# Will this change to a Trainium2 kernel pass its check?

The kernel runs 3 model parts in a row (gte, moonl, ernie) on the 8 cores of one Trainium2 chip. It is written with Tile and Bass and kept as a source tree under src/, which a build step joins into one file. The check builds it, runs it in the instruction-level simulator with the race detector on, and compares the outputs with a reference. The source before the change passes.

## The change

~~~diff
--- a/src/common/exchange.py
+++ b/src/common/exchange.py
@@ -1,12 +1,11 @@
 ALL = [list(range(8))]
-def send(tc, pieces, out):
-    with tc.collective(replica_groups=ALL, shared_outs=[out], sems=1) as cc:
-        total = 0
-        for dst, src, form, pattern in pieces:
-            total += cc.remote_dma_broadcast_einops(dst, src, remote_sem=cc.sems[0], **{form: pattern})
-        cc.wait_inc(cc.sems[0], total, acquire=[out])
-def gather(tc, out, mine):
-    send(tc, [(out, mine, "repeat", "R p f -> S p R f")], out)
-def scatter(tc, out, mine):
-    send(tc, [(out, mine, "rearrange", "R p S f -> S p R f")], out)
+def opened(tc, landing, sems):
+    return tc.collective(replica_groups=ALL, shared_outs=landing, sems=sems)
+def send(cc, sem, out, mine, form, pattern):
+    n = cc.remote_dma_broadcast_einops(out, mine, remote_sem=cc.sems[sem], **{form: pattern})
+    cc.wait_inc(cc.sems[sem], n, acquire=[out])
+def gather(cc, sem, out, mine):
+    send(cc, sem, out, mine, "repeat", "R p f -> S p R f")
+def scatter(cc, sem, out, mine):
+    send(cc, sem, out, mine, "rearrange", "R p S f -> S p R f")
 
--- a/src/moonl/plan.py
+++ b/src/moonl/plan.py
@@ -11,18 +11,18 @@
     p.up = a.at("w1", 22016, "moonl_up", [128, 8, 352])
     p.down = a.at("w1", 27648, "moonl_down", [128, 3, 1024])
     p.wo = a.at("w0", 0, "moonl_wo", [128, 8, 1024])
-    p.cs = a.at("act", 35840, "moonl_cs", [128, 2, 4, 16])
-    p.cs8 = a.at("act", 36096, "moonl_cs8", [128, 2, 4, 128])
-    p.cos = a.at("act", 38144, "moonl_cos", [128, 512])
-    p.sin = a.at("act", 39168, "moonl_sin", [128, 512])
-    p.own_cs = a.at("act", 40192, "moonl_own_cs", [64, 2, 16])
-    p.own_cs4 = a.at("act", 40256, "moonl_own_cs4", [64, 2, 64])
-    p.own_cos = a.at("act", 40512, "moonl_own_cos", [64, 64])
-    p.own_sin = a.at("act", 40640, "moonl_own_sin", [64, 64])
+    p.cs = a.at("act", 38400, "moonl_cs", [128, 2, 4, 16])
+    p.cs8 = a.at("act", 38656, "moonl_cs8", [128, 2, 4, 128])
+    p.cos = a.at("act", 40704, "moonl_cos", [128, 512])
+    p.sin = a.at("act", 41728, "moonl_sin", [128, 512])
+    p.own_cs = a.at("act", 42752, "moonl_own_cs", [64, 2, 16])
+    p.own_cs4 = a.at("act", 42816, "moonl_own_cs4", [64, 2, 64])
+    p.own_cos = a.at("act", 43072, "moonl_own_cos", [64, 64])
+    p.own_sin = a.at("act", 43200, "moonl_own_sin", [64, 64])
     p.sq = a.at("act", 22336, "moonl_sq", [128, 8, 64])
     p.r = a.at("act", 23360, "moonl_r", [128, 64], F32)
     p.h = a.at("act", 23616, "moonl_h", [128, 8, 64])
-    p.lk = a.at("act", 24640, "moonl_lk", [128, 3, 64])
+    p.lk = a.at("act", 43328, "moonl_lk", [128, 3, 64])
     p.kt_own = [a.at("act", 25024 + 256 * i, f"moonl_kt_own{i}", [32, 64], F32) for i in range(2)]
     p.h_all = a.at("rx", 16384, "moonl_h_all", [128, 8, 512])
     p.lk_all = a.at("rx", 24576, "moonl_lk_all", [128, 3, 512])
--- a/src/schedule.py
+++ b/src/schedule.py
@@ -25,8 +25,12 @@
 def run(tc, ins, outs):
     nc = tc.nc
     a, s = Arena(nc), sems.alloc(tc)
-    c, g = consts.place(a), gte_plan.place(a)
-    y0_dram = nc.dram_tensor("y0_gathered", [8, 80, 768], BF)
+    c, g, m, e = consts.place(a), gte_plan.place(a), moonl_plan.place(a), ernie_plan.place(a)
+    y0_dram, y1_dram = nc.dram_tensor("y0_gathered", [8, 80, 768], BF), nc.dram_tensor("y1_gathered", [8, 64, 1024], BF)
+    landing = [t[:] for t in (*g.mix, g.x1_all, g.y_all, y0_dram, m.h_all, m.lk_all, m.mix, m.h2_all, m.y_all, y1_dram, e.x_all, e.z_all, e.y_all)]
+    with tc.manual_schedule(), exchange.opened(tc, landing, 14) as cc:
+        program(tc, nc, ins, outs, cc, a, s, c, g, m, e, y0_dram, y1_dram)
+def program(tc, nc, ins, outs, cc, a, s, c, g, m, e, y0_dram, y1_dram):
     pid = nc.sync.partition_id()
     gte_rows.run(tc, nc, c, g, a, s, ins, nc.vector.partition_id())
     consts.build(nc, c)
@@ -34,59 +38,56 @@
     gte_mix.load_weights(nc, g, ins)
     gte_ffn.load_weights(nc, g, ins)
     gte_project.run(tc, nc, c, g, a, s)
+    moonl_load.load_weights(nc, m, ins)
+    moonl_load.load_ffn_weights(nc, m, ins)
+    ernie_load.load_angles(nc, e, ins)
     consts.vector_columns(nc, c, a.bank_bf(7))
     gte_attend.run(nc, c, g, a)
-    exchange.send(tc, [(g.mix[i][:], g.mix_send[i][:], "rearrange", "R p S i -> S p R i") for i in range(1)], g.mix[0][:])
-    exchange.send(tc, [(g.mix[1][:], g.mix_send[1][:], "rearrange", "R p S i -> S p R i")], g.mix[1][:])
+    for i in range(2):
+        exchange.scatter(cc, i, g.mix[i][:], g.mix_send[i][:])
     gte_mix.run(nc, c, g, a)
-    exchange.gather(tc, g.x1_all[:], g.x1[:].rearrange("p m r -> p (m r)"))
+    exchange.gather(cc, 2, g.x1_all[:], g.x1[:].rearrange("p m r -> p (m r)"))
+    moonl_load.load_mix_weights(nc, m, ins)
+    moonl_load.load_angles(nc, m, ins, pid)
     gte_ffn.run(nc, g, a)
-    exchange.scatter(tc, g.y_all[:], g.y_send[:])
-    gte_finish.run(nc, c, g, a)
-    gte_finish.rows(nc, c, g, a)
-    exchange.send(tc, [(y0_dram[:], g.y0_rows[:], "repeat", "R p f -> S R p f")], y0_dram[:])
-    gte_finish.store(nc, y0_dram, outs[0])
-    m = moonl_plan.place(a)
-    y1_dram = nc.dram_tensor("y1_gathered", [8, 64, 1024], BF)
-    moonl_load.load_angles(nc, m, ins, pid)
-    moonl_load.load_weights(nc, m, ins)
-    moonl_load.load_mix_weights(nc, m, ins)
-    moonl_load.load_ffn_weights(nc, m, ins)
+    exchange.scatter(cc, 3, g.y_all[:], g.y_send[:])
     moonl_load.pack(nc, m)
     moonl_load.spread_angles(nc, m)
     moonl_load.turn_angles(nc, c, m, a)
     nc.gpsimd.memset(m.lk[:], 0.0)
+    gte_finish.run(nc, c, g, a)
     moonl_enter.normed(nc, c, m, a, g.y0)
-    exchange.gather(tc, m.h_all[:], m.h[:].rearrange("p k i -> p (k i)"))
+    exchange.gather(cc, 4, m.h_all[:], m.h[:].rearrange("p k i -> p (k i)"))
     moonl_enter.latents(nc, c, m, a)
-    exchange.send(tc, [(m.lk_all[:].rearrange("p k (r i) -> p k r i", r=8), m.lk[:], "repeat", "R p k i -> S p k R i")], m.lk_all[:])
+    exchange.send(cc, 5, m.lk_all[:].rearrange("p k (r i) -> p k r i", r=8), m.lk[:], "repeat", "R p k i -> S p k R i")
+    gte_finish.rows(nc, c, g, a)
+    exchange.send(cc, 6, y0_dram[:], g.y0_rows[:], "repeat", "R p f -> S R p f")
+    ernie_load.load_weights(nc, e, ins)
+    ernie_load.load_ffn_weights(nc, e, ins)
     moonl_project.run(nc, m, a)
     moonl_attend.run(nc, c, m, a)
-    exchange.scatter(tc, m.mix[:], m.mix_send[:])
-    moonl_mix.run(nc, c, m, a, g.y0)
-    exchange.gather(tc, m.h2_all[:], m.h2[:].rearrange("p k i -> p (k i)"))
-    moonl_ffn.run(nc, m, a)
-    exchange.scatter(tc, m.y_all[:], m.y_send[:])
-    moonl_finish.run(nc, c, m, a)
-    moonl_finish.rows(nc, c, m, a)
-    exchange.send(tc, [(y1_dram[:], m.y1_rows[:], "repeat", "R p f -> S R p f")], y1_dram[:])
-    nc.sync.dma_start(out=outs[1][:].rearrange("(r p) f -> r p f", r=8), in_=y1_dram[:])
-    e = ernie_plan.place(a)
-    ernie_load.load_angles(nc, e, ins)
-    ernie_load.load_weights(nc, e, ins)
-    ernie_load.load_ffn_weights(nc, e, ins)
+    exchange.scatter(cc, 7, m.mix[:], m.mix_send[:])
+    gte_finish.store(nc, y0_dram, outs[0])
     ernie_load.load_values(nc, e, ins)
     ernie_load.build_turn(nc, c, e, a.bank_bf(7))
+    moonl_mix.run(nc, c, m, a, g.y0)
+    exchange.gather(cc, 8, m.h2_all[:], m.h2[:].rearrange("p k i -> p (k i)"))
+    moonl_ffn.run(nc, m, a)
+    exchange.scatter(cc, 9, m.y_all[:], m.y_send[:])
     ernie_load.turn_keys(nc, c, e, a, ins)
+    moonl_finish.run(nc, c, m, a)
     ernie_enter.slices(nc, e, m.y1)
-    exchange.scatter(tc, e.x_all[:], e.x_send[:])
+    exchange.scatter(cc, 10, e.x_all[:], e.x_send[:])
+    moonl_finish.rows(nc, c, m, a)
     ernie_enter.normed(nc, c, e, a)
     ernie_enter.project(nc, c, e, a)
+    exchange.send(cc, 11, y1_dram[:], m.y1_rows[:], "repeat", "R p f -> S R p f")
     ernie_attend.run(nc, c, e, a)
     ernie_mix.part(nc, c, e, a)
-    exchange.gather(tc, e.z_all[:], e.z_part[:])
+    exchange.gather(cc, 12, e.z_all[:], e.z_part[:])
+    nc.sync.dma_start(out=outs[1][:].rearrange("(r p) f -> r p f", r=8), in_=y1_dram[:])
     ernie_mix.normed(nc, c, e, a)
     ernie_ffn.run(nc, e, a)
-    exchange.gather(tc, e.y_all[:], e.y_part[:])
+    exchange.gather(cc, 13, e.y_all[:], e.y_part[:])
     ernie_finish.run(nc, c, e, a, outs[2])
 
~~~

## Review

The diff moves moonl and ernie weight loads ahead of gte work and moves nine tiles on the region act. Which offsets, shapes and regions do the three plan files named in the diff's place calls give, so that tiles sharing bytes can be listed?

~~~text
$ grep -rnE 'a\.at\(|a\.bank|def at|Arena|alias' src
src/gte/mix.py:10:    z = a.bank(2)[:, 0:480].rearrange("p (m r) -> p m r", m=6)
src/gte/mix.py:11:    nc.tensor.matmul(a.bank(2)[:, 0:480], c.ident[:], p.xown[:].rearrange("p k i -> p (k i)"), start=True, stop=False, skip_group_check=True)
src/gte/mix.py:17:    stat = [a.bank(3)[:, 0:80], a.bank(4)[:, 0:80]]
src/gte/project.py:11:            out = a.bank(first + n)[:, 0:320]
src/gte/project.py:23:    return a.bank((6, 6, 7, 7, 3)[j])[:, 256 * (j % 2) : 256 * (j % 2) + 192]
src/gte/project.py:28:        plain, swapped, third = (a.bank(first + n)[:, 0:320] for n in range(3))
src/gte/project.py:46:        src = a.bank((6, 7, 3)[j // 2])[:, 0 : 256 * n].rearrange("p (j n) -> p j n", j=n)[:, :, 0:192].rearrange("p j (h e) -> p j h e", h=3)
src/gte/rows.py:31:        bank = a.bank_bf(t)[:, 0:768].rearrange("p (k n) -> p k n", k=6)
src/gte/rows.py:44:        bank = a.bank_bf(5 + i)[:, 0:640]
src/gte/rows.py:62:    packed, cols, order = s.dve[1], a.bank(7), ((BIAS, p.brow[:]), (WK, p.wk[:]), (WQ, p.wq[:]))
src/gte/plan.py:5:    p.wq = a.at("w0", 0, "gte_wq", [128, 6, 384])
src/gte/plan.py:6:    p.wk = a.at("w0", 4608, "gte_wk", [128, 6, 384])
src/gte/plan.py:7:    p.wv = a.at("w0", 9216, "gte_wv", [128, 6, 192])
src/gte/plan.py:8:    p.wo_a = a.at("w0", 11520, "gte_wo_a", [128, 4, 768])
src/gte/plan.py:9:    p.wo_b = a.at("w0", 17664, "gte_wo_b", [64, 4, 768])
src/gte/plan.py:10:    p.gate = a.at("w0", 23808, "gte_gate", [128, 6, 384])
src/gte/plan.py:11:    p.up = a.at("w0", 28416, "gte_up", [128, 6, 384])
src/gte/plan.py:12:    p.down = a.at("w0", 33024, "gte_down", [128, 3, 768])
src/gte/plan.py:13:    p.rows = a.at("kv", 0, "gte_rows", [128, 5, 768])
src/gte/plan.py:14:    p.cs = a.at("kv", 7680, "gte_cs", [128, 2, 5, 32])
src/gte/plan.py:15:    p.cs4 = a.at("kv", 8320, "gte_cs4", [128, 2, 5, 128])
src/gte/plan.py:16:    p.xt = a.at("kv", 10880, "gte_xt", [128, 6, 640])
src/gte/plan.py:17:    p.xq = a.at("kv", 18560, "gte_xq", [128, 6, 320])
src/gte/plan.py:18:    p.cst = a.at("kv", 22400, "gte_cst", [128, 2, 640])
src/gte/plan.py:19:    p.csq = a.at("kv", 24960, "gte_csq", [128, 2, 320])
src/gte/plan.py:20:    p.qt = a.at("kv", 26240, "gte_qt", [128, 2, 320])
src/gte/plan.py:21:    p.kt = a.at("kv", 27520, "gte_kt", [128, 2, 640])
src/gte/plan.py:22:    p.va = a.at("kv", 30080, "gte_va", [128, 5, 3, 128])
src/gte/plan.py:23:    p.t = [a.at("kv", 33920 + 1280 * i, f"gte_t{i}", [128, 320], F32) for i in range(4)]
src/gte/plan.py:24:    p.brow = a.at("kv", 39040, "gte_brow", [1, 2, 384])
src/gte/plan.py:25:    p.bv = a.at("kv", 40576, "gte_bv", [1, 192])
src/gte/plan.py:26:    p.bcol = a.at("kv", 40960, "gte_bcol", [128, 6], F32)
src/gte/plan.py:27:    p.xown = a.at("kv", 40992, "gte_xown", [128, 6, 80])
src/gte/plan.py:28:    p.pt = [a.at("act", 3200 * i, f"gte_pt{i}", [128, 5, 320]) for i in range(3)]
src/gte/plan.py:29:    p.diag = [a.at("act", 17792 + 640 * i, f"gte_diag{i}", [128, 320]) for i in range(3)]
src/gte/plan.py:30:    p.negm = a.at("act", 19712, "gte_negm", [128, 16], F32)
src/gte/plan.py:31:    p.rec = a.at("act", 19776, "gte_rec", [64, 320], F32)
src/gte/plan.py:32:    p.mix_send = [a.at("act", 21056, "gte_mix_send0", [128, 8, 40]), a.at("act", 21696, "gte_mix_send1", [64, 8, 40])]
src/gte/plan.py:33:    p.mix = [a.at("rx", 27648, "gte_mix0", [128, 8, 40]), a.at("rx", 28288, "gte_mix1", [64, 8, 40])]
src/gte/plan.py:34:    p.zb = a.at("act", 22336, "gte_zb", [128, 6, 80])
(193 lines in all)
~~~

The result gave gte tiles only as far as gte_zb at act 22336, since it stopped at 40 lines; moonl and ernie placements were not shown. From the diff's hunk in src/moonl/plan.py: which bytes of w0, w1, act, kv and rx does each moonl tile take, so that the early loads can be set against gte_wo_a, gte_wo_b, gte_gate and the rest?

~~~text
$ cat -n src/moonl/plan.py | sed -n '1,60p'
1	from types import SimpleNamespace
2	from src.common.arena import BF, F32
3	def place(a):
4	    p = SimpleNamespace()
5	    p.wq = a.at("w1", 0, "moonl_wq", [128, 8, 192])
6	    p.wq4 = a.at("w1", 3072, "moonl_wq4", [128, 8, 256])
7	    p.wkv = a.at("w1", 7168, "moonl_wkv", [128, 8, 320])
8	    p.lift = a.at("w1", 12288, "moonl_lift", [128, 2, 256])
9	    p.lift4 = a.at("w1", 13312, "moonl_lift4", [128, 2, 256])
10	    p.gate = a.at("w1", 16384, "moonl_gate", [128, 8, 352])
11	    p.up = a.at("w1", 22016, "moonl_up", [128, 8, 352])
12	    p.down = a.at("w1", 27648, "moonl_down", [128, 3, 1024])
13	    p.wo = a.at("w0", 0, "moonl_wo", [128, 8, 1024])
14	    p.cs = a.at("act", 35840, "moonl_cs", [128, 2, 4, 16])
15	    p.cs8 = a.at("act", 36096, "moonl_cs8", [128, 2, 4, 128])
16	    p.cos = a.at("act", 38144, "moonl_cos", [128, 512])
17	    p.sin = a.at("act", 39168, "moonl_sin", [128, 512])
18	    p.own_cs = a.at("act", 40192, "moonl_own_cs", [64, 2, 16])
19	    p.own_cs4 = a.at("act", 40256, "moonl_own_cs4", [64, 2, 64])
20	    p.own_cos = a.at("act", 40512, "moonl_own_cos", [64, 64])
21	    p.own_sin = a.at("act", 40640, "moonl_own_sin", [64, 64])
22	    p.sq = a.at("act", 22336, "moonl_sq", [128, 8, 64])
23	    p.r = a.at("act", 23360, "moonl_r", [128, 64], F32)
24	    p.h = a.at("act", 23616, "moonl_h", [128, 8, 64])
25	    p.lk = a.at("act", 24640, "moonl_lk", [128, 3, 64])
26	    p.kt_own = [a.at("act", 25024 + 256 * i, f"moonl_kt_own{i}", [32, 64], F32) for i in range(2)]
27	    p.h_all = a.at("rx", 16384, "moonl_h_all", [128, 8, 512])
28	    p.lk_all = a.at("rx", 24576, "moonl_lk_all", [128, 3, 512])
29	    p.qt = [a.at("act", 1024 * h, f"moonl_qt{h}", [96, 512]) for h in range(2)]
30	    p.kt = [a.at("act", 2048 + 1024 * h, f"moonl_kt{h}", [96, 512]) for h in range(2)]
31	    p.t = [a.at("act", 4096 + 2048 * i, f"moonl_t{i}", [64, 512], F32) for i in range(2)]
32	    p.va = a.at("act", 8192, "moonl_va", [128, 4, 2, 128])
33	    p.pt = [a.at("act", 10240 + 2560 * h, f"moonl_pt{h}", [128, 1280]) for h in range(2)]
34	    p.diag = [a.at("act", 15360 + 1024 * h, f"moonl_diag{h}", [128, 512]) for h in range(2)]
35	    p.negm = a.at("act", 17408, "moonl_negm", [128, 8], F32)
36	    p.rec = a.at("act", 17440, "moonl_rec", [64, 512], F32)
37	    p.mix_send = a.at("act", 19488, "moonl_mix_send", [128, 8, 64])
38	    p.mix = a.at("rx", 27648, "moonl_mix", [128, 8, 64])
39	    p.z = a.at("act", 25536, "moonl_z", [128, 8, 64], F32)
40	    p.h2 = a.at("act", 27584, "moonl_h2", [128, 8, 64])
41	    p.h2_all = a.at("rx", 0, "moonl_h2_all", [128, 8, 512])
42	    p.act = [a.at("act", 28608 + 2048 * i, f"moonl_act{i}", [128, 512], F32) for i in range(2)]
43	    p.hid = a.at("act", 32704, "moonl_hid", [128, 3, 512])
44	    p.y_send = a.at("act", 0, "moonl_y_send", [128, 8, 512])
45	    p.y_all = a.at("rx", 8192, "moonl_y_all", [128, 8, 512])
46	    p.y1 = a.at("act", 20512, "moonl_y1", [128, 8, 64])
47	    p.y1_rows = a.at("act", 40768, "moonl_y1_rows", [64, 1024])
48	    return p
~~~

The gte placements on act after gte_zb at 22336 remain unread, because the first result stopped at 40 of 193 lines. From gte_zb at src/gte/plan.py:34: where do the later gte tiles lie, in particular those on act near 24640, 38400 and 43328, and which tiles of rx do they take?

~~~text
$ cat -n src/gte/plan.py | sed -n '34,70p'
34	    p.zb = a.at("act", 22336, "gte_zb", [128, 6, 80])
35	    p.c = a.at("act", 23296, "gte_c", [128, 6, 80], F32)
36	    p.sq = a.at("act", 25216, "gte_sq", [128, 6, 80])
37	    p.r = a.at("act", 26176, "gte_r", [128, 80], F32)
38	    p.n = a.at("act", 26496, "gte_n", [128, 6, 80], F32)
39	    p.x1 = a.at("act", 28416, "gte_x1", [128, 6, 80])
40	    p.y0 = a.at("act", 29376, "gte_y0", [128, 6, 80])
41	    p.y0_rows = a.at("act", 30336, "gte_y0_rows", [80, 768])
42	    p.x1_all = a.at("rx", 0, "gte_x1_all", [128, 8, 480])
43	    p.act = [a.at("act", 31872 + 1280 * i, f"gte_act{i}", [128, 320], F32) for i in range(2)]
44	    p.hid = a.at("act", 34432, "gte_hid", [128, 3, 640])
45	    p.y_send = a.at("act", 0, "gte_y_send", [128, 8, 480])
46	    p.y_all = a.at("rx", 8192, "gte_y_all", [128, 8, 480])
47	    return p
~~~

Ernie placements have not been shown by any result so far. From ernie_plan.place in the diff's hunk of src/schedule.py: which bytes of w0, w1, kv, act and rx do the ernie tiles take, now that ernie loads start while gte and moonl tiles still live?

~~~text
$ cat -n src/ernie/plan.py | sed -n '1,60p'
1	from types import SimpleNamespace
2	from src.common.arena import BF, F32
3	def place(a):
4	    p = SimpleNamespace()
5	    p.wq = a.at("w0", 16384, "ernie_wq", [128, 8, 1024])
6	    p.wk = a.at("w0", 32768, "ernie_wk", [128, 8, 128])
7	    p.wv = a.at("w0", 34816, "ernie_wv", [128, 8, 128])
8	    p.wo = a.at("w1", 0, "ernie_wo", [128, 8, 1024])
9	    p.gate = a.at("w2", 0, "ernie_gate", [128, 8, 384])
10	    p.up = a.at("w2", 6144, "ernie_up", [128, 8, 384])
11	    p.down = a.at("w2", 12288, "ernie_down", [128, 3, 1024])
12	    p.v = a.at("kv", 0, "ernie_v", [128, 6, 11, 128])
13	    p.kt = a.at("kv", 16896, "ernie_kt", [128, 6, 1408])
14	    p.k = [a.at("kv", 33792 + 2816 * i, f"ernie_k{i}", [128, 11, 128]) for i in range(3)]
15	    p.x_send = a.at("act", 8192, "ernie_x_send", [128, 8, 48])
16	    p.x_all = a.at("rx", 16384, "ernie_x_all", [128, 8, 48])
17	    p.sq = a.at("act", 8960, "ernie_sq", [128, 8, 24])
18	    p.r = a.at("act", 9344, "ernie_r", [128, 24], F32)
19	    p.h = a.at("act", 9440, "ernie_h", [128, 8, 6])
20	    p.qk = a.at("act", 9536, "ernie_qk", [128, 54])
21	    p.qkr = a.at("act", 9664, "ernie_qkr", [128, 54])
22	    p.vn = a.at("act", 9792, "ernie_vn", [128, 6], F32)
23	    p.top = a.at("act", 9824, "ernie_top", [128, 48])
24	    p.negm = a.at("act", 9920, "ernie_negm", [48, 1], F32)
25	    p.diag = a.at("act", 9952, "ernie_diag", [48, 48])
26	    p.pt = a.at("act", 10048, "ernie_pt", [128, 6, 11, 8])
27	    p.pn = a.at("act", 11104, "ernie_pn", [128, 48], F32)
28	    p.tot = a.at("act", 11296, "ernie_tot", [128, 48], F32)
29	    p.o = a.at("act", 11488, "ernie_o", [128, 48], F32)
30	    p.mix = a.at("act", 11680, "ernie_mix", [128, 48])
31	    p.z_part = a.at("act", 11776, "ernie_z_part", [128, 48], F32)
32	    p.z_all = a.at("rx", 17408, "ernie_z_all", [128, 8, 48], F32)
33	    p.z = a.at("act", 11968, "ernie_z", [128, 8, 24], F32)
34	    p.h2 = a.at("act", 12736, "ernie_h2", [128, 8, 24])
35	    p.act = a.at("act", 13120, "ernie_act", [128, 72], F32)
36	    p.hid = a.at("act", 13408, "ernie_hid", [128, 3, 24])
37	    p.y_part = a.at("act", 13568, "ernie_y_part", [128, 192], F32)
38	    p.y_all = a.at("rx", 19456, "ernie_y_all", [128, 8, 192], F32)
39	    p.y = a.at("act", 14336, "ernie_y", [128, 192], F32)
40	    p.y2 = a.at("act", 15104, "ernie_y2", [128, 8, 24])
41	    p.y2_rows = a.at("act", 42816, "ernie_y2_rows", [24, 1024])
42	    p.cs = a.at("const", 2720, "ernie_cs", [2, 64])
43	    p.cs2 = a.at("const", 2848, "ernie_cs2", [2, 128])
44	    p.cols = a.at("const", 3104, "ernie_cols", [128, 2], F32)
45	    p.turn_a = a.at("const", 3136, "ernie_turn_a", [128, 128])
46	    return p
~~~

Ernie_wo takes w1 0 to 16384 (8*1024*2 bytes), which covers moonl_wq, moonl_wq4, moonl_wkv, moonl_lift and moonl_lift4 on w1. The hazards are ernie_wo over live moonl weights, w0 and kv over gte tiles, act overlays, and remote landings in rx without a barrier per collective. From ernie_load.load_weights in the diff: which function loads ernie_wo, and on which queue?

~~~text
$ cat -n src/ernie/load.py | sed -n '1,60p'
1	from concourse import mybir
2	OP = mybir.AluOpType
3	def load_angles(nc, p, ins):
4	    nc.sync.dma_start(out=p.cs[0:1, :], in_=ins["ernie_cos"][:])
5	    nc.sync.dma_start(out=p.cs[1:2, :], in_=ins["ernie_sin"][:])
6	def build_turn(nc, c, p, bank_bf):
7	    pairs = p.cs2[:].rearrange("p (i two) -> p i two", two=2)
8	    for side in range(2):
9	        nc.gpsimd.tensor_copy(pairs[:, :, side], p.cs[:])
10	    nc.tensor.transpose(bank_bf[:, 0:2], p.cs2[:], c.ident[0:2, 0:2])
11	    nc.vector.tensor_copy(p.cols[:], bank_bf[:, 0:2])
12	    nc.gpsimd.tensor_scalar(p.turn_a[:], c.swap_signed[:], p.cols[:, 1:2], None, OP.mult)
13	    nc.gpsimd.tensor_scalar(c.turn[:], c.ident[:], p.cols[:, 0:1], None, OP.mult)
14	    nc.gpsimd.tensor_tensor(c.turn[:], c.turn[:], p.turn_a[:], OP.add)
15	def load_weights(nc, p, ins):
16	    for w, name in ((p.wq, "q"), (p.wk, "k"), (p.wv, "v"), (p.wo, "o")):
17	        nc.sync.dma_start(out=w[:], in_=ins["ernie_w_" + name][:].rearrange("(c p) n -> p c n", p=128))
18	def load_ffn_weights(nc, p, ins):
19	    for w, name in ((p.gate, "gate"), (p.up, "up"), (p.down, "down")):
20	        nc.sync.dma_start(out=w[:], in_=ins["ernie_w_" + name][:].rearrange("(c p) n -> p c n", p=128))
21	def load_values(nc, p, ins):
22	    for u in range(6):
23	        nc.sync.dma_start(out=p.v[:, u], in_=ins["ernie_v_past"][u, 0].rearrange("(p j) e -> p j e", p=128))
24	def turn_keys(nc, c, p, a, ins):
25	    for u in range(6):
26	        k = p.k[u % 3]
27	        nc.sync.dma_start(out=k[:], in_=ins["ernie_k_past"][u, 0].rearrange("(p j) e -> p j e", p=128))
28	        both = a.pair[u % 2][:].bitcast(p.k[0].dtype)
29	        for j in range(11):
30	            nc.tensor.transpose(both[:, 128 * j : 128 * j + 128], k[:, j, :], c.ident[:])
31	        if u % 2:
32	            nc.scalar.copy(p.kt[:, u, :], both[:, 0:1408])
33	        else:
34	            nc.vector.tensor_copy(p.kt[:, u, :], both[:, 0:1408])
~~~

Ernie_wo, by src/ernie/plan.py:8, shares w1 with moonl_wq, moonl_wq4 and the lifts by src/moonl/plan.py:5-9, while the diff puts ernie_load.load_weights ahead of moonl_project.run. From that call in the hunk of src/schedule.py: which of those moonl weights does src/moonl/project.py read, and on which engine?

~~~text
$ cat -n src/moonl/project.py | sed -n '1,50p'
1	from concourse import mybir
2	OP = mybir.AluOpType
3	def queries(nc, p, a):
4	    h = p.h_all[:].rearrange("p r (k i) -> p r k i", k=8)
5	    plain, turned = a.bank(0), a.bank(1)
6	    for m, out in enumerate((plain, turned)):
7	        for k in range(8):
8	            nc.tensor.matmul(out, p.wq4[:, k, 128 * m : 128 * m + 128], h[:, :, k, :], start=k == 0, stop=k == 7)
9	    for head in range(2):
10	        nc.scalar.copy(p.qt[head][0:64, :], plain[64 * head : 64 * head + 64])
11	    nc.vector.tensor_tensor(p.t[0][:], turned[0:64], p.cos[0:64, :], OP.mult)
12	    nc.vector.tensor_tensor(p.t[1][:], turned[64:128], p.sin[64:128, :], OP.mult)
13	    for head in range(2):
14	        half = slice(32 * head, 32 * head + 32)
15	        nc.vector.tensor_tensor(p.qt[head][64:96, :], p.t[0][half, :], p.t[1][half, :], OP.add)
16	def keys(nc, p, a):
17	    lat = p.lk_all
18	    out = a.bank(2)
19	    for k in range(2):
20	        nc.tensor.matmul(out, p.lift4[:, k, 0:128], lat[:, k, :], start=k == 0, stop=k == 1)
21	    for head in range(2):
22	        nc.scalar.copy(p.kt[head][0:64, :], out[64 * head : 64 * head + 64])
23	        nc.vector.tensor_copy(p.kt[head][64:96, :], lat[0:32, 2, :])
24	def values(nc, p, a):
25	    bank = a.bank(3).rearrange("p (j n) -> p j n", j=4)
26	    for j in range(4):
27	        for k in range(2):
28	            nc.tensor.matmul(bank[:, j, :], p.lk_all[:, k, 128 * j : 128 * j + 128], p.lift4[:, k, 128:256], start=k == 0, stop=k == 1)
29	    nc.scalar.copy(p.va[:, :, :, 0:64], bank.rearrange("p j (h e) -> p j h e", h=2))
30	def run(nc, p, a):
31	    nc.gpsimd.memset(p.va[:, :, :, 64:128], 1.0)
32	    queries(nc, p, a)
33	    keys(nc, p, a)
34	    values(nc, p, a)
~~~

The plan files give overlapping tiles their byte offsets through a.at, and both plans import from src.common.arena. From that import at src/moonl/plan.py:2: how does src/common/arena.py place a tensor, does it check overlaps or record orders between tiles that share bytes, and how large are the regions?

~~~text
$ grep -rnE . src/common/arena.py
1:from concourse import mybir
2:BF, F32 = mybir.dt.bfloat16, mybir.dt.float32
3:REGIONS = {
4:    "const": (0, 4096),
5:    "w0": (4096, 38912),
6:    "w1": (43008, 33792),
7:    "w2": (76800, 18432),
8:    "kv": (95232, 42240),
9:    "rx": (137472, 28928),
10:    "act": (166400, 45312),
11:}
12:SIZE = 211712
13:class Arena:
14:    def __init__(self, nc):
15:        slab = nc.alloc_sbuf_tensor("arena", [128, SIZE], mybir.dt.uint8)
16:        self.nc, self.base = nc, nc.lookup_mloc(slab).addr
17:        self.pair = [nc.alloc_psum_tensor(f"pair{i}", [128, 1024], F32) for i in range(4)]
18:    def at(self, region, offset, name, shape, dtype=BF):
19:        start, size = REGIONS[region]
20:        bytes_ = mybir.dt.size(dtype)
21:        for n in shape[1:]:
22:            bytes_ *= n
23:        assert offset % 32 == 0 and offset + bytes_ <= size, (region, name, offset, bytes_)
24:        return self.nc.alloc_sbuf_tensor_at(name, shape, dtype, offset=self.base + start + offset)
25:    def bank(self, i):
26:        return self.pair[i // 2][:, 512 * (i % 2) : 512 * (i % 2) + 512]
27:    def bank_bf(self, i):
28:        return self.bank(i).bitcast(BF)
~~~

Ernie_wo is loaded inside load_weights on the sync queue (src/ernie/load.py:16-17) before src/moonl/project.py:8, 20 and 28 read moonl_wq4 and moonl_lift4; src/common/arena.py:18-24 checks region bounds, not overlap. From manual_schedule in the diff: where do the libraries handle it, and where do they treat overlapping tensors or reads of memory last written through another tensor?

~~~text
$ grep -rnE 'manual_schedule|alloc_sbuf_tensor_at|another tensor|stale|uninit|unwritten|owner|race_detect|overlap' lib/concourse
(library or docs, not printed)
~~~

The result pointed to lib/concourse/tile_rust.pyi:667 for manual_schedule, and its cut list showed no check of reads through another tensor. From manual_schedule and the allocation by fixed offset in src/common/arena.py:24: what do the docs say about order between overlapping tensors?

~~~text
$ grep -rnE 'manual_schedule|alloc_sbuf_tensor_at|another tensor|other tensor|overlapping (tensor|alloc|bytes|mem)|stale read|race detector|same bytes|uninitiali[sz]ed' docs
(library or docs, not printed)
~~~

Whether overlays written in program order are ordered is undecided. From src/moonl/project.py:8, 20 and 28: which other lines of src/moonl load, pack or read moonl_wq, moonl_wq4, moonl_wkv, moonl_lift and moonl_lift4, and on which engines?

~~~text
$ grep -rnE 'p\.(wq4|wq|wkv|lift4|lift|wo|lk|lk_all|cos|sin|cs8)\b|^def ' src/moonl
src/moonl/mix.py:6:def run(nc, c, p, a, y0):
src/moonl/mix.py:12:            nc.tensor.matmul(z[:, m, :], p.wo[:, r, 128 * m : 128 * m + 128], p.mix[:, r, :], start=False, stop=r == 7)
src/moonl/project.py:3:def queries(nc, p, a):
src/moonl/project.py:8:            nc.tensor.matmul(out, p.wq4[:, k, 128 * m : 128 * m + 128], h[:, :, k, :], start=k == 0, stop=k == 7)
src/moonl/project.py:11:    nc.vector.tensor_tensor(p.t[0][:], turned[0:64], p.cos[0:64, :], OP.mult)
src/moonl/project.py:12:    nc.vector.tensor_tensor(p.t[1][:], turned[64:128], p.sin[64:128, :], OP.mult)
src/moonl/project.py:16:def keys(nc, p, a):
src/moonl/project.py:17:    lat = p.lk_all
src/moonl/project.py:20:        nc.tensor.matmul(out, p.lift4[:, k, 0:128], lat[:, k, :], start=k == 0, stop=k == 1)
src/moonl/project.py:24:def values(nc, p, a):
src/moonl/project.py:28:            nc.tensor.matmul(bank[:, j, :], p.lk_all[:, k, 128 * j : 128 * j + 128], p.lift4[:, k, 128:256], start=k == 0, stop=k == 1)
src/moonl/project.py:30:def run(nc, p, a):
src/moonl/plan.py:3:def place(a):
src/moonl/plan.py:5:    p.wq = a.at("w1", 0, "moonl_wq", [128, 8, 192])
src/moonl/plan.py:6:    p.wq4 = a.at("w1", 3072, "moonl_wq4", [128, 8, 256])
src/moonl/plan.py:7:    p.wkv = a.at("w1", 7168, "moonl_wkv", [128, 8, 320])
src/moonl/plan.py:8:    p.lift = a.at("w1", 12288, "moonl_lift", [128, 2, 256])
src/moonl/plan.py:9:    p.lift4 = a.at("w1", 13312, "moonl_lift4", [128, 2, 256])
src/moonl/plan.py:13:    p.wo = a.at("w0", 0, "moonl_wo", [128, 8, 1024])
src/moonl/plan.py:15:    p.cs8 = a.at("act", 36096, "moonl_cs8", [128, 2, 4, 128])
src/moonl/plan.py:16:    p.cos = a.at("act", 38144, "moonl_cos", [128, 512])
src/moonl/plan.py:17:    p.sin = a.at("act", 39168, "moonl_sin", [128, 512])
src/moonl/plan.py:25:    p.lk = a.at("act", 24640, "moonl_lk", [128, 3, 64])
src/moonl/plan.py:28:    p.lk_all = a.at("rx", 24576, "moonl_lk_all", [128, 3, 512])
src/moonl/enter.py:5:def rows_of(y0):
src/moonl/enter.py:7:def normed(nc, c, p, a, y0):
src/moonl/enter.py:13:def latents(nc, c, p, a):
src/moonl/enter.py:17:            nc.tensor.matmul(down[0 : hi - lo, m, :], p.wkv[:, k, lo:hi], p.h[:, k, :], start=k == 0, stop=k == 7)
src/moonl/enter.py:20:    norm.rms_apply(nc, down, consts.columns(c, "moonl_g_c"), p.r[:], p.lk, (0, 1))
src/moonl/enter.py:23:    nc.vector.tensor_tensor(p.lk[0:32, 2, :], p.kt_own[0][:], p.kt_own[1][:], OP.add)
src/moonl/finish.py:3:def run(nc, c, p, a):
src/moonl/finish.py:8:def rows(nc, c, p, a):
src/moonl/ffn.py:4:def run(nc, p, a):
src/moonl/attend.py:5:def row_max(nc, c, p, a, h):
src/moonl/attend.py:13:def weights(nc, c, p, a, h):
src/moonl/attend.py:21:def mix(nc, p, a, h):
src/moonl/attend.py:29:def run(nc, c, p, a):
src/moonl/load.py:3:def load_angles(nc, p, ins, pid):
src/moonl/load.py:7:def load_weights(nc, p, ins):
src/moonl/load.py:9:    nc.sync.dma_start(out=p.wkv[:, :, 0:288], in_=by_rows("moonl_w_kv"))
(58 lines in all)
~~~

The docs, file programming-models/02-tile.md at lines 154 and 184, say that two tensors put on shared bytes by alloc_sbuf_tensor_at under different names count as aliases, whose accesses Tile orders outside the body of a critical section with done= and at its edges, and that in a manual schedule each listed engine (all engines, if none is listed) issues in written order while Tile still adds the waits for the data. From the overlay of moonl_wq4 and ernie_wo: do the simulator sources name a check that stops a read through one tensor of bytes last written through another?

~~~text
$ grep -rnE '(last written|overwritten|clobber|written (by|through)|belongs to|different tensor|another (tensor|alloc|memory|memloc)|other (tensor|memloc)|[Ss]tale (read|data)|[Uu]ninitialized|StaleRead|AliasRead|never written)' lib/concourse/bass_interp.py
(library or docs, not printed)
~~~

The lines shown place moonl_wq4 on w1 3072 to 7168 and read it in src/moonl/project.py:8, but its writer was not shown. From moonl_load.load_weights and moonl_load.pack in the diff: which engines write moonl_wq, moonl_wq4 and moonl_lift4, and do those writes come before the ernie_wo load in the changed order?

~~~text
$ cat -n src/moonl/load.py | sed -n '1,60p'
1	from concourse import bass, mybir
2	OP = mybir.AluOpType
3	def load_angles(nc, p, ins, pid):
4	    for i, name in enumerate(("moonl_cos", "moonl_sin")):
5	        nc.sync.dma_start(out=p.cs[:, i], in_=ins[name][:].rearrange("(t p) e -> p t e", p=128))
6	        nc.sync.dma_start(out=p.own_cs[:, i, :], in_=ins[name][bass.ds(pid * 64, 64), :])
7	def load_weights(nc, p, ins):
8	    by_rows = lambda name: ins[name][:].rearrange("(c p) n -> p c n", p=128)
9	    nc.sync.dma_start(out=p.wkv[:, :, 0:288], in_=by_rows("moonl_w_kv"))
10	    nc.sync.dma_start(out=p.wq[:], in_=by_rows("moonl_w_q"))
11	    nc.sync.dma_start(out=p.lift[:], in_=by_rows("moonl_w_lift"))
12	def load_ffn_weights(nc, p, ins):
13	    for w, name in ((p.gate, "gate"), (p.up, "up")):
14	        nc.sync.dma_start(out=w[:], in_=ins["moonl_w_" + name][:].rearrange("(c p) n -> p c n", p=128))
15	    down = ins["moonl_w_down"]
16	    nc.sync.dma_start(out=p.down[:, 0:2, :], in_=down[0:256, :].rearrange("(c p) n -> p c n", p=128))
17	    nc.sync.dma_start(out=p.down[0:96, 2, :], in_=down[256:352, :])
18	def load_mix_weights(nc, p, ins):
19	    nc.sync.dma_start(out=p.wo[:], in_=ins["moonl_w_o"][:].rearrange("(c p) n -> p c n", p=128))
20	def pack(nc, p):
21	    q = p.wq[:].rearrange("p c (h e) -> p c h e", h=2)
22	    nc.gpsimd.tensor_copy(p.wq4[:, :, 0:128].rearrange("p c (h e) -> p c h e", h=2), q[:, :, :, 0:64])
23	    nc.gpsimd.tensor_copy(p.wq4[:, :, 128:192].rearrange("p c (h e) -> p c h e", h=2), q[:, :, :, 64:96])
24	    for side in range(2):
25	        out = p.wq4[:, :, 192:256].rearrange("p c (h s e) -> p c h s e", h=2, s=2)[:, :, :, side, :]
26	        nc.gpsimd.tensor_copy(out, q[:, :, :, 80 - 16 * side : 96 - 16 * side])
27	        nc.gpsimd.tensor_copy(p.wkv[:, :, 288 + 16 * side : 304 + 16 * side], p.wkv[:, :, 272 - 16 * side : 288 - 16 * side])
28	    lift = p.lift[:].rearrange("p c (h s e) -> p c h s e", h=2, s=2)
29	    for s in range(2):
30	        nc.gpsimd.tensor_copy(p.lift4[:, :, 128 * s : 128 * s + 128].rearrange("p c (h e) -> p c h e", h=2), lift[:, :, :, s, :])
31	def spread_angles(nc, p):
32	    for cs, out, n in ((p.cs, p.cs8, 8), (p.own_cs, p.own_cs4, 4)):
33	        q = out[:].rearrange("p i t (q e) -> p i t q e", q=n) if n == 8 else out[:].rearrange("p i (q e) -> p i q e", q=n)
34	        for k in range(n):
35	            nc.gpsimd.tensor_copy(q[:, 0, ..., k, :], cs[:, 0])
36	            nc.gpsimd.tensor_scalar(q[:, 1, ..., k, :], cs[:, 1], (-1.0, 1.0)[k % 2], None, OP.mult)
37	def turn_angles(nc, c, p, a):
38	    for i, (out, own) in enumerate(((p.cos, p.own_cos), (p.sin, p.own_sin))):
39	        bank = a.bank_bf(6 + i)
40	        for t in range(4):
41	            nc.tensor.transpose(bank[:, 128 * t : 128 * t + 128], p.cs8[:, i, t, :], c.ident[:])
42	        nc.tensor.transpose(bank[0:64, 512:576], p.own_cs4[:, i, :], c.ident[0:64, 0:64])
43	        nc.vector.tensor_copy(out[:], bank[:, 0:512])
44	        nc.vector.tensor_copy(own[:], bank[0:64, 512:576])
~~~

The read of src/moonl/load.py showed gpsimd packing moonl_wq4 and moonl_lift4 at lines 20-30, called before the ernie_wo load in the changed order. The grep in bass_interp.py showed no check for reads of another tensor's bytes, so how the simulator reports one is likely rather than seen. With the overlay worked through, which failure does the check print?

## Verdict

1. The change opens one collective, places the plans together and moves loads earlier. ernie_load.load_weights now stands before moonl_project.run; before, it followed moonl_finish.rows and the store of outs[1].
2. src/ernie/plan.py:8 puts ernie_wo at w1 0, [128, 8, 1024] bf16: 8*1024*2 = 16384 bytes. src/moonl/plan.py:6 puts moonl_wq4 at 3072, 8*256*2 = 4096 bytes, to 7168; line 9 puts moonl_lift4 at 13312, 2*256*2 = 1024 bytes, to 14336. Both lie inside ernie_wo.
3. src/moonl/load.py:20-30 packs these tiles on gpsimd first. src/ernie/load.py:16-17 then loads ernie_wo by nc.sync. src/moonl/project.py:8, 20 and 28 read them afterwards on the tensor engine. Before, program order placed the load after those reads.
4. Arena.at (src/common/arena.py:18-24) checks bounds and alignment, not overlap. By the docs, Tile orders accesses to such aliases outside the body of a critical section with done= and at its edges, so the load likely completes before the matmuls: no race, but the bytes belong to ernie_wo.
5. moonl_lk at 43328 to 43712 clears moonl_own_sin, which ends at 43328, and fits act's 45312 bytes. moonl_cs at 38400 clears gte_hid, 34432+3840 = 38272.
6. moonl_wo on w0 is loaded after gte_mix.run in written order, the likely last reader of gte_wo_a. Remote landings in rx and the wait counts remain open; their code was not read.
7. The w1 overlay weighs most: the matmuls read bytes that are now another tensor's. Wrong values is the other reading, if the simulator does not check this.

Forecast: bad read.

## The check

~~~text
tile_stack_gte_moonl_ernie.py: 34 modules, 1034 lines
E   concourse.bass_interp.WorkerFailure: Worker process crashed during simulation: 1 (exit code 1), 2 (exit code 1), 3 (exit code 1), 4 (exit code 1), 5 (exit code 1), 6 (exit code 1), 8 (exit code 1)
E   Worker 1 raised RuntimeError: Attempt to read data for sbuf tensor timed_kernel/moonl_wq4_160 (id: 73) accessed memory that's potentially conflicting with
E     - timed_kernel/ernie_wo_212 (debug: Some(OpDebugInfo(OpDebugInfoData { op_name: None, tensorizer_id: None, filename: Some("tile_stack_gte_moonl_ernie.py"), lineno: Some(27), bass_funcname: Some("common_arena__Arena.at"), kernel_name: Some("test_tile_stack_gte_moonl_ernie:timed_kernel"), 
E    [len(self.mem_ids) = 164]
E   caused by RuntimeError: in instruction I-2307: OpDebugInfo(OpDebugInfoData { op_name: None, tensorizer_id: None, filename: Some("tile_stack_gte_moonl_ernie.py"), lineno: Some(906), bass_funcname: Some("moonl_project__queries"), kernel_name: Some("test_tile_stack_gte_moonl_ernie:timed_kernel"), 
E   (The other workers' errors are in this exception's `raised`, and on stderr.)
1 failed
~~~

## Finding the cause

The check printed that moonl_project__queries, reading moonl_wq4, met bytes last written through ernie_wo, so the overlay on w1 is confirmed and the failure that the check prints is a failed read. From that message: where do ernie_load.load_weights and moonl_project.run stand in the changed src/schedule.py, and which lines there stand between them?

~~~text
$ cat -n src/schedule.py | sed -n '30,95p'
30	    landing = [t[:] for t in (*g.mix, g.x1_all, g.y_all, y0_dram, m.h_all, m.lk_all, m.mix, m.h2_all, m.y_all, y1_dram, e.x_all, e.z_all, e.y_all)]
31	    with tc.manual_schedule(), exchange.opened(tc, landing, 14) as cc:
32	        program(tc, nc, ins, outs, cc, a, s, c, g, m, e, y0_dram, y1_dram)
33	def program(tc, nc, ins, outs, cc, a, s, c, g, m, e, y0_dram, y1_dram):
34	    pid = nc.sync.partition_id()
35	    gte_rows.run(tc, nc, c, g, a, s, ins, nc.vector.partition_id())
36	    consts.build(nc, c)
37	    consts.load_vectors(nc, c, ins)
38	    gte_mix.load_weights(nc, g, ins)
39	    gte_ffn.load_weights(nc, g, ins)
40	    gte_project.run(tc, nc, c, g, a, s)
41	    moonl_load.load_weights(nc, m, ins)
42	    moonl_load.load_ffn_weights(nc, m, ins)
43	    ernie_load.load_angles(nc, e, ins)
44	    consts.vector_columns(nc, c, a.bank_bf(7))
45	    gte_attend.run(nc, c, g, a)
46	    for i in range(2):
47	        exchange.scatter(cc, i, g.mix[i][:], g.mix_send[i][:])
48	    gte_mix.run(nc, c, g, a)
49	    exchange.gather(cc, 2, g.x1_all[:], g.x1[:].rearrange("p m r -> p (m r)"))
50	    moonl_load.load_mix_weights(nc, m, ins)
51	    moonl_load.load_angles(nc, m, ins, pid)
52	    gte_ffn.run(nc, g, a)
53	    exchange.scatter(cc, 3, g.y_all[:], g.y_send[:])
54	    moonl_load.pack(nc, m)
55	    moonl_load.spread_angles(nc, m)
56	    moonl_load.turn_angles(nc, c, m, a)
57	    nc.gpsimd.memset(m.lk[:], 0.0)
58	    gte_finish.run(nc, c, g, a)
59	    moonl_enter.normed(nc, c, m, a, g.y0)
60	    exchange.gather(cc, 4, m.h_all[:], m.h[:].rearrange("p k i -> p (k i)"))
61	    moonl_enter.latents(nc, c, m, a)
62	    exchange.send(cc, 5, m.lk_all[:].rearrange("p k (r i) -> p k r i", r=8), m.lk[:], "repeat", "R p k i -> S p k R i")
63	    gte_finish.rows(nc, c, g, a)
64	    exchange.send(cc, 6, y0_dram[:], g.y0_rows[:], "repeat", "R p f -> S R p f")
65	    ernie_load.load_weights(nc, e, ins)
66	    ernie_load.load_ffn_weights(nc, e, ins)
67	    moonl_project.run(nc, m, a)
68	    moonl_attend.run(nc, c, m, a)
69	    exchange.scatter(cc, 7, m.mix[:], m.mix_send[:])
70	    gte_finish.store(nc, y0_dram, outs[0])
71	    ernie_load.load_values(nc, e, ins)
72	    ernie_load.build_turn(nc, c, e, a.bank_bf(7))
73	    moonl_mix.run(nc, c, m, a, g.y0)
74	    exchange.gather(cc, 8, m.h2_all[:], m.h2[:].rearrange("p k i -> p (k i)"))
75	    moonl_ffn.run(nc, m, a)
76	    exchange.scatter(cc, 9, m.y_all[:], m.y_send[:])
77	    ernie_load.turn_keys(nc, c, e, a, ins)
78	    moonl_finish.run(nc, c, m, a)
79	    ernie_enter.slices(nc, e, m.y1)
80	    exchange.scatter(cc, 10, e.x_all[:], e.x_send[:])
81	    moonl_finish.rows(nc, c, m, a)
82	    ernie_enter.normed(nc, c, e, a)
83	    ernie_enter.project(nc, c, e, a)
84	    exchange.send(cc, 11, y1_dram[:], m.y1_rows[:], "repeat", "R p f -> S R p f")
85	    ernie_attend.run(nc, c, e, a)
86	    ernie_mix.part(nc, c, e, a)
87	    exchange.gather(cc, 12, e.z_all[:], e.z_part[:])
88	    nc.sync.dma_start(out=outs[1][:].rearrange("(r p) f -> r p f", r=8), in_=y1_dram[:])
89	    ernie_mix.normed(nc, c, e, a)
90	    ernie_ffn.run(nc, e, a)
91	    exchange.gather(cc, 13, e.y_all[:], e.y_part[:])
92	    ernie_finish.run(nc, c, e, a, outs[2])
~~~

The message names ernie_wo as the tensor on the bytes of moonl_wq4; the moonl readers of moonl_wq4 and moonl_lift4 were printed earlier. From ernie_wo at src/ernie/plan.py:8: which lines of src/ernie read wq, wk, wv and wo, so that a later load still precedes its readers?

~~~text
$ grep -rnE '\b(p|e)\.(wq|wk|wv|wo)\b' src/ernie
src/ernie/mix.py:10:            nc.tensor.matmul(out, p.wo[:, g, 128 * m : 128 * m + 128], p.mix[:, g:48:8], start=False, stop=g == 7)
src/ernie/plan.py:5:    p.wq = a.at("w0", 16384, "ernie_wq", [128, 8, 1024])
src/ernie/plan.py:6:    p.wk = a.at("w0", 32768, "ernie_wk", [128, 8, 128])
src/ernie/plan.py:7:    p.wv = a.at("w0", 34816, "ernie_wv", [128, 8, 128])
src/ernie/plan.py:8:    p.wo = a.at("w1", 0, "ernie_wo", [128, 8, 1024])
src/ernie/enter.py:16:        w = p.wq[:, :, 128 * m : 128 * m + 128] if m < 8 else (p.wk, p.wv)[m - 8][:]
src/ernie/load.py:16:    for w, name in ((p.wq, "q"), (p.wk, "k"), (p.wv, "v"), (p.wo, "o")):
~~~

The message covers ernie_wo over moonl_wq4 alone and does not show whether other tiles of w0 stay live. From ernie_wq at src/ernie/plan.py:5, which shares w0 with gte_wo_b, gte_gate and gte_up: which lines of src/gte read those weights, and do they precede the ernie loads?

~~~text
$ grep -rnE '\b(p|g)\.(wo_a|wo_b|gate|up|down)\b' src/gte
src/gte/mix.py:5:    nc.sync.dma_start(out=p.wo_a[:], in_=by_group[0:128])
src/gte/mix.py:6:    nc.sync.dma_start(out=p.wo_b[:], in_=by_group[128:192])
src/gte/mix.py:15:            nc.tensor.matmul(z[:, m, :], p.wo_a[:, g, cols], p.mix[0][:, 2 * g : 2 * g + 2, :], start=False, stop=False, skip_group_check=True)
src/gte/mix.py:16:            nc.tensor.matmul(z[:, m, :], p.wo_b[:, g, cols], p.mix[1][:, 2 * g : 2 * g + 2, :], start=False, stop=g == 3, skip_group_check=True)
src/gte/plan.py:8:    p.wo_a = a.at("w0", 11520, "gte_wo_a", [128, 4, 768])
src/gte/plan.py:9:    p.wo_b = a.at("w0", 17664, "gte_wo_b", [64, 4, 768])
src/gte/plan.py:10:    p.gate = a.at("w0", 23808, "gte_gate", [128, 6, 384])
src/gte/plan.py:11:    p.up = a.at("w0", 28416, "gte_up", [128, 6, 384])
src/gte/plan.py:12:    p.down = a.at("w0", 33024, "gte_down", [128, 3, 768])
src/gte/ffn.py:4:    nc.sync.dma_start(out=p.gate[:], in_=ins["gte_w_gate"][:].rearrange("(c p) n -> p c n", p=128))
src/gte/ffn.py:5:    nc.sync.dma_start(out=p.up[:], in_=ins["gte_w_up"][:].rearrange("(c p) n -> p c n", p=128))
src/gte/ffn.py:6:    nc.sync.dma_start(out=p.down[:], in_=ins["gte_w_down"][:].rearrange("(c p) n -> p c n", p=128))
src/gte/ffn.py:12:            for out, w in ((gate, p.gate), (up, p.up)):
src/gte/ffn.py:22:                nc.tensor.matmul(out, p.down[:, f, 128 * m : 128 * m + 128], p.hid[:, f, 320 * n : 320 * n + 320], start=f == 0, stop=f == 2)
~~~

The last results showed ernie_wq, ernie_wk and ernie_wv loaded after gte_ffn.run, whose lines 12 and 22 read gte_gate, gte_up and gte_down, and ernie_wo first read in src/ernie/mix.py:10. Does the check pass when the load of the ernie attention weights follows the reads in moonl_project.run?

The message names moonl_wq4, read by moonl_project__queries, on bytes last written through ernie_wo. src/ernie/plan.py:8 puts ernie_wo on w1 from 0 to 16384 (8*1024*2 bytes); src/moonl/plan.py:6 and 9 put moonl_wq4 at 3072 and moonl_lift4 at 13312, inside it. The change moved ernie_load.load_weights to src/schedule.py:65, ahead of moonl_project.run at line 67. src/moonl/load.py:22-30 packs both tiles at line 54 of the schedule, then src/ernie/load.py:16-17 overwrites them, then src/moonl/project.py:8, 20 and 28 read them. The load has to follow these reads. The first reader of ernie_wo, src/ernie/mix.py:10, comes at schedule line 86, and the w2 loads may stay early.

~~~diff
--- a/src/schedule.py
+++ b/src/schedule.py
@@ -62,9 +62,9 @@
     exchange.send(cc, 5, m.lk_all[:].rearrange("p k (r i) -> p k r i", r=8), m.lk[:], "repeat", "R p k i -> S p k R i")
     gte_finish.rows(nc, c, g, a)
     exchange.send(cc, 6, y0_dram[:], g.y0_rows[:], "repeat", "R p f -> S R p f")
-    ernie_load.load_weights(nc, e, ins)
     ernie_load.load_ffn_weights(nc, e, ins)
     moonl_project.run(nc, m, a)
+    ernie_load.load_weights(nc, e, ins)
     moonl_attend.run(nc, c, m, a)
     exchange.scatter(cc, 7, m.mix[:], m.mix_send[:])
     gte_finish.store(nc, y0_dram, outs[0])
~~~

The read of moonl_wq4 should find its own bytes, because the ernie_wo load now waits for the matmuls of moonl_project.run. The check likely passes; the remote landings in rx, whose code was not read, are the likeliest place for another failure.

~~~text
tile_stack_gte_moonl_ernie.py: 34 modules, 1034 lines
Relative error of output 0 in the simulator: 3.593e-03
Relative error of output 1 in the simulator: 6.306e-03
Relative error of output 2 in the simulator: 8.143e-03
1 passed
~~~

The fix was run again with one part left out at a time (lines of the changed kernel):
- src/schedule.py:65: needed; without it: E   concourse.bass_interp.WorkerFailure: Worker process crashed during simulation: 1 (exit code 1), 3 (exit code 1), 4 (exit code 1), 5 (exit code 1), 7 (exit code 1), 8 (exit code 1)
- src/schedule.py:68: needed; without it: E   concourse.bass_interp.WorkerFailure: Worker process crashed during simulation: 1 (exit code 1), 2 (exit code 1), 3 (exit code 1), 4 (exit code 1), 5 (exit code 1), 7 (exit code 1), 8 (exit code 1)

## Why

The change moved ernie_load.load_weights in src/schedule.py ahead of moonl_project.run. It loads ernie_wo on nc.sync, and src/ernie/plan.py places ernie_wo on w1 from 0 to 16384, over moonl_wq4 at 3072 to 7168. src/moonl/load.py packs moonl_wq4 earlier, so the load overwrote it before src/moonl/project.py read it. The failed run names moonl_wq4, read in moonl_project__queries, in conflict with ernie_wo. With load_weights behind moonl_project.run the check passed; with the early call kept as well, it failed again. That patch moved all four ernie attention loads together, so it does not isolate ernie_wo. With the load of ernie_wo written between the packing of moonl_wq4 and its reads in project.py, the check failed; in the source before the change and in the version that passed, the load stood after those reads.

Read before the verdict: src/moonl/plan.py:1-60, src/gte/plan.py:34-70, src/ernie/plan.py:1-60, src/ernie/load.py:1-60, src/moonl/project.py:1-50, src/moonl/load.py:1-60.
